# Will this change to a Trainium2 kernel pass its check?

The kernel runs 3 model parts in a row (w2v, aftf, olmo1) on the 8 cores of one Trainium2 chip. It is written with Tile and Bass and kept as a source tree under src/, which a build step joins into one file. The check builds it, runs it in the instruction-level simulator with the race detector on, and compares the outputs with a reference. The source before the change passes.

## The change

~~~diff
--- a/src/common/arena.py
+++ b/src/common/arena.py
@@ -17,7 +17,7 @@
         check(plan)
         base = nc.lookup_mloc(slab).addr
         self.t = {n: nc.alloc_sbuf_tensor_at(n, list(s), t, offset=base + o) for n, (o, s, t, _, _) in plan.items()}
-        for name, shape in (("y0_root", [1280, 1024]), ("y1_root", [512, 1024]), ("y2_root0", [256, 1024]), ("y2_root1", [256, 1024])):
+        for name, shape in (("y0_root", [1280, 1024]), ("y1_root0", [256, 1024]), ("y1_root1", [256, 1024]), ("y2_root0", [256, 1024]), ("y2_root1", [256, 1024])):
             self.t[name] = nc.dram_tensor(name, shape, BF16)
         self.pair = [nc.alloc_psum_tensor(f"pair{i}", [128, 2, 512], F32) for i in range(PAIRS)]
     def __getitem__(self, name):
--- a/src/schedule.py
+++ b/src/schedule.py
@@ -88,8 +88,8 @@
             gather(K, p.hd, p.h)
         mlp.run(K, B, (3,), (0, 1))
         fold = olmo1_fold.Fold(K, 1)
-        olmo1_fold.steps(K, fold, 8)
-    with exchange.round_of(K, 6, "p2_0_d0", "p2_0_d1", "z3_d", "pB_d0", "pB_d1", "y0_root"):
+        olmo1_fold.steps(K, fold, 6)
+    with exchange.round_of(K, 7, "p2_0_d0", "p2_0_d1", "z3_d", "pB_d0", "pB_d1", "y0_root", "y1_root0"):
         mlp.run(K, C, range(4), range(4), loads=olmo1_load.gate_up(K, "gate10", "gate11"))
         scatter(K, "p2_0_d0", "p2_0_s0")
         mlp.run(K, C, downs=range(4, 8))
@@ -97,6 +97,7 @@
         mlp.run(K, B, downs=(2, 3, 4), beside=fold, every=2)
         finish.run(K, C, ("stg2", 2))
         stores.send_stripes(K, a["y0_root"], w2v.A.stripes, a["yA"])
+        stores.send_rows(K, a["y1_root0"], a["y2"][0:32, :])
         olmo1_enter.run(K, a["y2"])
         mlp.run(K, B, downs=(5, 6))
         olmo1_enter.columns(K)
@@ -109,13 +110,13 @@
         z3()
         scatter(K, "pB_d0", "pB_s0")
         scatter(K, "pB_d1", "pB_s1")
-    names = ("p2_1_d0", "p2_1_d1", "p3_d0", "p3_d1", "y0_root", "y1_root", "y2_root0", "y2_root1")
+    names = ("p2_1_d0", "p2_1_d1", "p3_d0", "p3_d1", "y0_root", "y1_root1", "y2_root0", "y2_root1")
     with exchange.round_of(K, 8, *names):
         gateup.quarter(K, 0, olmo1_load.down(K, "dn00", "dn01"))
         for q in range(1, 4):
             gateup.quarter(K, q)
         load_(K, "olmo1_3", olmo1_load.down(K, "dn10", "dn11"))
-        stores.store(K, *stores.stripe_moves(K, a["y0_root"], w2v.A.stripes))
+        stores.store(K, *stores.stripe_moves(K, a["y0_root"], w2v.A.stripes), (K.outs[1][0:256, :], a["y1_root0"][:, :]))
         mlp.run(K, D, downs=range(8))
         scatter(K, "p2_1_d0", "p2_1_s0")
         scatter(K, "p2_1_d1", "p2_1_s1")
@@ -129,10 +130,11 @@
         down.total(K, 0)
         stores.send_rows(K, a["y2_root0"], a["y3"][:, 0:1024])
         finish.run(K, D)
-        stores.send_stripes(K, a["y1_root"], ((0, 1), (256, 1)), a["y2"])
+        stores.send_rows(K, a["y1_root1"], a["y2"][32:64, :])
         down.total(K, 1)
         stores.send_rows(K, a["y2_root1"], a["y3"][:, 1024:2048])
-    stores.store(K, (K.outs[2][:, 0:1024], a["y2_root0"][:, :]), *((K.outs[1][:, c : c + 512], a["y1_root"][:, c : c + 512]) for c in (0, 512)))
+    stores.store(K, (K.outs[2][:, 0:1024], a["y2_root0"][:, :]))
+    stores.store(K, (K.outs[1][256:512, :], a["y1_root1"][:, :]))
     stores.store(K, (K.outs[2][:, 1024:2048], a["y2_root1"][:, :]))
 def gather(K, dst, src, later=False):
     return exchange.gather(K, K.A[dst][:, :, :], K.A[src][:, :, :], later)
~~~

## Review

The change splits y1_root into two halves, sends the first half in an earlier round, and lowers olmo1_fold.steps from 8 to 6. This look at src/schedule.py is to show what runs in each round and in which order the sends, stores and rounds stand.

~~~text
$ cat -n src/schedule.py | sed -n '60,139p'
60	        mlp.run(K, A, downs=range(4, 8))
61	        pA = scatter(K, "pA_d1", "pA_s1", later=True)
62	        attend.steps(K, both, 5)
63	        olmo1_fold.steps(K, fold, 5)
64	        pA()
65	        scatter(K, "mixB_d", "mixB_s")
66	        aftf_load.cast(K)
67	    with exchange.round_of(K, 5, "x1_d", "hB_d", "mix2_d", "h2_d0", "h2_d1"):
68	        finish.run(K, A, ("stg2", 0))
69	        enter.run(K, a["yA"])
70	        project.matmuls(K, B)
71	        project.columns(K, aftf_groups.ENTER)
72	        x1 = gather(K, "x1_d", "x1_s", later=True)
73	        project.norm(K, B)
74	        project.columns(K, B)
75	        x1()
76	        gather(K, "hB_d", "hB_s")
77	        near.flip(K)
78	        olmo1_fold.steps(K, fold)
79	        warm.run(K, 12)
80	        mix.run(K, aftf_load.late(K) + olmo1_load.gate_up(K, "up11"))
81	        scatter(K, "mix2_d", "mix2_s")
82	        mlp.run(K, B, (0, 1))
83	        project.matmuls(K, P, olmo1_load.gate_up(K, "up10"))
84	        project.norm(K, P)
85	        mlp.run(K, B, (2,))
86	        for p in (C, D):
87	            project.columns(K, p)
88	            gather(K, p.hd, p.h)
89	        mlp.run(K, B, (3,), (0, 1))
90	        fold = olmo1_fold.Fold(K, 1)
91	        olmo1_fold.steps(K, fold, 8)
92	    with exchange.round_of(K, 6, "p2_0_d0", "p2_0_d1", "z3_d", "pB_d0", "pB_d1", "y0_root"):
93	        mlp.run(K, C, range(4), range(4), loads=olmo1_load.gate_up(K, "gate10", "gate11"))
94	        scatter(K, "p2_0_d0", "p2_0_s0")
95	        mlp.run(K, C, downs=range(4, 8))
96	        scatter(K, "p2_0_d1", "p2_0_s1")
97	        mlp.run(K, B, downs=(2, 3, 4), beside=fold, every=2)
98	        finish.run(K, C, ("stg2", 2))
99	        stores.send_stripes(K, a["y0_root"], w2v.A.stripes, a["yA"])
100	        olmo1_enter.run(K, a["y2"])
101	        mlp.run(K, B, downs=(5, 6))
102	        olmo1_enter.columns(K)
103	        z3 = gather(K, "z3_d", "z3_s", later=True)
104	        mlp.run(K, B, downs=(7,))
105	        mlp.run(K, D, range(4))
106	        down.residual(K)
107	        olmo1_fold.steps(K, fold)
108	        warm.run(K, 20)
109	        z3()
110	        scatter(K, "pB_d0", "pB_s0")
111	        scatter(K, "pB_d1", "pB_s1")
112	    names = ("p2_1_d0", "p2_1_d1", "p3_d0", "p3_d1", "y0_root", "y1_root", "y2_root0", "y2_root1")
113	    with exchange.round_of(K, 8, *names):
114	        gateup.quarter(K, 0, olmo1_load.down(K, "dn00", "dn01"))
115	        for q in range(1, 4):
116	            gateup.quarter(K, q)
117	        load_(K, "olmo1_3", olmo1_load.down(K, "dn10", "dn11"))
118	        stores.store(K, *stores.stripe_moves(K, a["y0_root"], w2v.A.stripes))
119	        mlp.run(K, D, downs=range(8))
120	        scatter(K, "p2_1_d0", "p2_1_s0")
121	        scatter(K, "p2_1_d1", "p2_1_s1")
122	        finish.run(K, B)
123	        stores.send_stripes(K, a["y0_root"], w2v.B.stripes, a["yB"])
124	        for c in range(4):
125	            down.part(K, c)
126	            if c % 2:
127	                scatter(K, f"p3_d{c // 2}", f"p3_s{c // 2}")
128	        stores.store(K, *stores.stripe_moves(K, a["y0_root"], w2v.B.stripes))
129	        down.total(K, 0)
130	        stores.send_rows(K, a["y2_root0"], a["y3"][:, 0:1024])
131	        finish.run(K, D)
132	        stores.send_stripes(K, a["y1_root"], ((0, 1), (256, 1)), a["y2"])
133	        down.total(K, 1)
134	        stores.send_rows(K, a["y2_root1"], a["y3"][:, 1024:2048])
135	    stores.store(K, (K.outs[2][:, 0:1024], a["y2_root0"][:, :]), *((K.outs[1][:, c : c + 512], a["y1_root"][:, c : c + 512]) for c in (0, 512)))
136	    stores.store(K, (K.outs[2][:, 1024:2048], a["y2_root1"][:, :]))
137	def gather(K, dst, src, later=False):
138	    return exchange.gather(K, K.A[dst][:, :, :], K.A[src][:, :, :], later)
139	def scatter(K, dst, src, later=False):
~~~

The change places the new send after line 99, the send of y0_root, and before olmo1_enter.run(a["y2"]), and the round opened at line 92 counts 6 exchanges, which the change makes 7. This grep is to list where round_of, send_rows, send_stripes, the y1_root tensors and the fold steps are defined and used.

~~~text
$ grep -rnE 'round_of|send_rows|send_stripes|stripe_moves|y1_root|y2_root|y0_root|"y2"|def store|class Fold|def steps' src
src/olmo1/down.py:23:            step = nc.tensor.transpose(ps[:, 32 * n : 32 * n + 32], a["y2"][0:32, 128 * n : 128 * n + 128], a["ident"][0:32, 0:32])
src/olmo1/down.py:26:        s.last(s.pe, a["y2"], a["ident"])
src/olmo1/fold.py:3:class Fold:
src/olmo1/fold.py:27:def steps(K, fold, n=None):
src/schedule.py:33:    with exchange.round_of(K, 6, "h0_1", "mixA_d", "mixB_d", "hA_d", "pA_d0", "pA_d1"):
src/schedule.py:67:    with exchange.round_of(K, 5, "x1_d", "hB_d", "mix2_d", "h2_d0", "h2_d1"):
src/schedule.py:92:    with exchange.round_of(K, 6, "p2_0_d0", "p2_0_d1", "z3_d", "pB_d0", "pB_d1", "y0_root"):
src/schedule.py:99:        stores.send_stripes(K, a["y0_root"], w2v.A.stripes, a["yA"])
src/schedule.py:100:        olmo1_enter.run(K, a["y2"])
src/schedule.py:112:    names = ("p2_1_d0", "p2_1_d1", "p3_d0", "p3_d1", "y0_root", "y1_root", "y2_root0", "y2_root1")
src/schedule.py:113:    with exchange.round_of(K, 8, *names):
src/schedule.py:118:        stores.store(K, *stores.stripe_moves(K, a["y0_root"], w2v.A.stripes))
src/schedule.py:123:        stores.send_stripes(K, a["y0_root"], w2v.B.stripes, a["yB"])
src/schedule.py:128:        stores.store(K, *stores.stripe_moves(K, a["y0_root"], w2v.B.stripes))
src/schedule.py:130:        stores.send_rows(K, a["y2_root0"], a["y3"][:, 0:1024])
src/schedule.py:132:        stores.send_stripes(K, a["y1_root"], ((0, 1), (256, 1)), a["y2"])
src/schedule.py:134:        stores.send_rows(K, a["y2_root1"], a["y3"][:, 1024:2048])
src/schedule.py:135:    stores.store(K, (K.outs[2][:, 0:1024], a["y2_root0"][:, :]), *((K.outs[1][:, c : c + 512], a["y1_root"][:, c : c + 512]) for c in (0, 512)))
src/schedule.py:136:    stores.store(K, (K.outs[2][:, 1024:2048], a["y2_root1"][:, :]))
src/common/arena.py:20:        for name, shape in (("y0_root", [1280, 1024]), ("y1_root", [512, 1024]), ("y2_root0", [256, 1024]), ("y2_root1", [256, 1024])):
src/common/exchange.py:7:def round_of(K, transfers, *filled):
src/common/stores.py:3:def send_stripes(K, dst, stripes, src):
src/common/stores.py:7:def send_rows(K, dst, src):
src/common/stores.py:9:def store(K, *moves):
src/common/stores.py:13:def stripe_moves(K, src, stripes):
src/aftf/groups.py:8:        wdn="wdn2", ps=f"p2_{h}_s", pd=f"p2_{h}_d", x="xC", y="y2",
src/aftf/plan.py:29:    "y2": (42 * KB, (64, 1024), BF16, 15, 17),
src/w2v/attend.py:96:def steps(K, attend, n):
~~~

The grep listed the definitions: round_of in src/common/exchange.py line 7, the sends and stores in src/common/stores.py. This look at src/common/stores.py is to show which queue, offsets and waits send_rows, send_stripes and store use.

~~~text
$ cat -n src/common/stores.py | sed -n '1,40p'
1	from src.common import exchange
2	from src.w2v.config import rows
3	def send_stripes(K, dst, stripes, src):
4	    def parts(rank):
5	        return [(rows(dst, first, step, 32 * rank, 32), src[32 * h : 32 * h + 32, :]) for h, (first, step) in enumerate(stripes)]
6	    exchange.to_root(K, dst, parts)
7	def send_rows(K, dst, src):
8	    exchange.to_root(K, dst, lambda rank: [(dst[32 * rank : 32 * rank + 32, :], src)])
9	def store(K, *moves):
10	    with K.tc.If(K.rank == 0):
11	        for dst, src in moves:
12	            K.nc.sync.dma_start(out=dst, in_=src)
13	def stripe_moves(K, src, stripes):
14	    return [(rows(K.outs[0], first, step, 0, 256), rows(src, first, step, 0, 256)) for first, step in stripes]
~~~

The grep listed round_of at line 7 of src/common/exchange.py, with a transfers count and filled names. This look is to show how transfers is counted, what each round waits for and what the filled names order.

~~~text
$ cat -n src/common/exchange.py | sed -n '1,70p'
1	from contextlib import contextmanager
2	from concourse import mybir
3	from concourse.replica_groups import get_cc_xor_peer_info
4	from src.common.section import whole
5	from src.common.types import CORES, GROUPS
6	@contextmanager
7	def round_of(K, transfers, *filled):
8	    outs = [whole(K.A[n]) for n in filled]
9	    with K.tc.collective(replica_groups=GROUPS, shared_outs=outs, sems=transfers) as cc:
10	        K.round = (cc, iter(cc.sems))
11	        yield
12	        assert next(K.round[1], None) is None, "the round has transfers left"
13	def send(K, dst, src, later, **how):
14	    cc, sems = K.round
15	    arrived = next(sems)
16	    with K.nc.named_scope("send_" + src.tensor.name):
17	        inc = cc.remote_dma_broadcast_einops(dst, src, remote_sem=arrived, **how)
18	        if later:
19	            return lambda: cc.wait_inc(arrived, inc, acquire=[dst], block_collective=True)
20	        cc.wait_inc(arrived, inc, acquire=[dst])
21	def gather(K, dst, src, later=False):
22	    flat = src if len(src.shape) == 2 else src.rearrange("p k t -> p (k t)")
23	    return send(K, dst, flat, later, repeat="R p c -> S p R c")
24	def scatter(K, dst, src, later=False):
25	    return send(K, dst, src, later, rearrange="R p S c -> S p R c")
26	def to_root(K, dst, parts):
27	    cc, sems = K.round
28	    arrived = next(sems)
29	    for place, src in parts(0):
30	        K.nc.sync.dma_start(out=place, in_=src)
31	    for arm in K.tc.SwitchCoreId([mybir.EngineType.Pool], n=128):
32	        rank = arm.logical % CORES
33	        if rank:
34	            peer = get_cc_xor_peer_info(arm.logical, rank)
35	            for place, src in parts(rank):
36	                cc.remote_dma(place, src, remote_sem=arrived, pid=peer.peer_pid, routing_id=peer.peer_routing_id, dma_engine_mask=peer.peer_dma_mask)
37	        else:
38	            masks = [get_cc_xor_peer_info(arm.logical + r, r).peer_dma_mask for r in range(1, CORES)]
39	            cc.wait_entry_barrier(synchronizes=[whole(dst)])
40	            cc.wait_inc(arrived, len(parts(0)) * sum(m.bit_count() for m in masks), acquire=[whole(dst)])
~~~

In src/common/exchange.py each send takes the next semaphore of the round in program order, so the new send shifts those after it and 7 matches 7 sends; in to_root the other ranks send with remote_dma and the root's arm passes arrived to cc.wait_inc. This look at src/olmo1/fold.py is to show what fold steps read, write and use when only 6 come before the round.

~~~text
$ cat -n src/olmo1/fold.py | sed -n '1,60p'
1	from src.common.section import section
2	from src.common.types import ALU
3	class Fold:
4	    def __init__(self, K, c):
5	        self.K, self.c, self.i, self.scaled, self.added = K, c, 0, [], []
6	        self.todo = [(w, k) for w in ("up", "gate") for k in range(8)]
7	    def into(self, s, _):
8	        self.s = s
9	    def step(self):
10	        if self.i < len(self.todo):
11	            self.scaled.append(self.scale(*self.todo[self.i]))
12	        if 0 < self.i <= len(self.todo):
13	            self.add(*self.todo[self.i - 1])
14	        self.i += 1
15	    def scale(self, w, k):
16	        s, a, nc = self.s, self.K.A, self.K.nc
17	        high, g, t = a[f"{w}{self.c}1"], a["vec3"], a[f"ft{self.c}{self.i % 3}"]
18	        s.last(s.dve, high, g, t)
19	        s.dve.wait(*self.added[-2:-1])
20	        return s.dve.tick(nc.vector.tensor_scalar(out=t[:, :], in0=high[:, k, :], scalar1=g[:, 8 + k : 9 + k], scalar2=None, op0=ALU.mult))
21	    def add(self, w, k):
22	        s, a, nc = self.s, self.K.A, self.K.nc
23	        low, g, t = a[f"{w}{self.c}0"], a["vec3"], a[f"ft{self.c}{(self.i - 1) % 3}"]
24	        s.dve.wait(self.scaled[self.i - 1])
25	        s.last(s.dve, low, g, t)
26	        self.added.append(s.dve.tick(nc.vector.scalar_tensor_tensor(out=low[:, k, :], in0=low[:, k, :], scalar=g[:, k : k + 1], in1=t[:, :], op0=ALU.mult, op1=ALU.add)))
27	def steps(K, fold, n=None):
28	    left = len(fold.todo) + 1 - fold.i
29	    n = left if n is None else min(n, left)
30	    if not n:
31	        return
32	    with section(K, f"fold{fold.c}{fold.i}") as s:
33	        fold.into(s, None)
34	        for _ in range(n):
35	            fold.step()
~~~

The schedule has mlp.run with beside=fold and every=2 in the round opened at line 92; the code of mlp.run has not been seen. This grep over src is to show where beside, every and the fold tiles are handled.

~~~text
$ grep -rnE 'beside|every|fold' src
src/olmo1/fold.py:27:def steps(K, fold, n=None):
src/olmo1/fold.py:28:    left = len(fold.todo) + 1 - fold.i
src/olmo1/fold.py:32:    with section(K, f"fold{fold.c}{fold.i}") as s:
src/olmo1/fold.py:33:        fold.into(s, None)
src/olmo1/fold.py:35:            fold.step()
src/schedule.py:9:from src.olmo1 import fold as olmo1_fold
src/schedule.py:55:        fold = olmo1_fold.Fold(K, 0)
src/schedule.py:56:        olmo1_fold.steps(K, fold, 10)
src/schedule.py:63:        olmo1_fold.steps(K, fold, 5)
src/schedule.py:78:        olmo1_fold.steps(K, fold)
src/schedule.py:90:        fold = olmo1_fold.Fold(K, 1)
src/schedule.py:91:        olmo1_fold.steps(K, fold, 8)
src/schedule.py:97:        mlp.run(K, B, downs=(2, 3, 4), beside=fold, every=2)
src/schedule.py:107:        olmo1_fold.steps(K, fold)
src/common/stream.py:21:def folded(K, name, src, k=8):
src/common/mlp.py:47:def run(K, p, ups=(), downs=(), beside=None, loads=(), every=1):
src/common/mlp.py:51:        if beside:
src/common/mlp.py:52:            beside.into(s, (4,))
src/common/mlp.py:57:                if beside and banks.i % every == 0:
src/common/mlp.py:58:                    beside.step()
src/aftf/load.py:2:from src.common.stream import blocked, folded
src/aftf/load.py:18:        *(folded(K, f"w{n}2", "aftf_w_" + n) for n in "kvq"),
src/aftf/load.py:19:        folded(K, "wup2", "aftf_w_mup"),
src/w2v/load.py:2:from src.common.stream import blocked, folded
src/w2v/load.py:20:    return [folded(K, f"w{n}1", "w2v_w_" + n) for n in "vkq"]
src/w2v/load.py:22:    return [blocked(K, "wo1", "w2v_w_o"), folded(K, "wup1", "w2v_w_up"), blocked(K, "wdn1", "w2v_w_down")]
~~~

Fold steps are 17 in all, scaling step i and adding step i-1 on DVE, with the first 8 on up and the next 8 on gate. This look at src/common/mlp.py is to show how many fold steps line 97 takes and what those steps wait for.

~~~text
$ cat -n src/common/mlp.py | sed -n '1,80p'
1	from src.common.section import section
2	from src.common.types import ACTF
3	def chunks(T):
4	    n = 8 if 8 * T <= 512 else 4
5	    return [(r, n) for r in range(0, 8, n)]
6	class Banks:
7	    def __init__(self, K, s):
8	        self.K, self.s, self.i, self.emptied = K, s, 0, []
9	    def take(self, n):
10	        self.s.pe.wait(*self.emptied[-2:-1] if self.i > 1 else ())
11	        self.i += 1
12	        return self.K.A.bank(6 + (self.i - 1) % 2)[:, 0:n]
13	    def give(self, mark):
14	        self.emptied.append(mark)
15	        return mark
16	def up(K, s, p, banks, tiles):
17	    nc, a, T = K.nc, K.A, p.T
18	    h, w, hid = a[p.hd], a[p.wup], a[p.hid]
19	    for j in tiles:
20	        for r0, nr in chunks(T):
21	            ps = banks.take(nr * T)
22	            for k in range(8):
23	                cols = h[:, r0 : r0 + nr, T * k : T * k + T]
24	                mm = nc.tensor.matmul(ps, lhsT=w[:, k, 128 * j : 128 * j + 128], rhs=cols, start=k == 0, stop=k == 7)
25	            s.act.wait(s.pe.tick(mm))
26	            b, out = a[p.vec][:, p.bup + j : p.bup + j + 1], hid[:, j, r0 * T : r0 * T + nr * T]
27	            s.last(s.pe, h, w)
28	            s.last(s.act, hid, a[p.vec], a.pair[3])
29	            banks.give(s.act.tick(nc.scalar.activation(out=out, in_=ps, func=ACTF.Gelu_apprx_tanh, bias=b)))
30	            yield
31	def down(K, s, p, banks, tiles):
32	    nc, a, T = K.nc, K.A, p.T
33	    w, hid = a[p.wdn], a[p.hid]
34	    s.pe.wait(*banks.emptied[-1:])
35	    for j in tiles:
36	        for r0, nr in chunks(T):
37	            ps = banks.take(nr * T)
38	            for k in range(4):
39	                mm = nc.tensor.matmul(ps, lhsT=w[:, k, 128 * j : 128 * j + 128], rhs=hid[:, k, r0 * T : r0 * T + nr * T], start=k == 0, stop=k == 3)
40	            e, copy = ((s.dve, nc.vector.tensor_copy), (s.act, nc.scalar.copy))[banks.i % 2]
41	            e.wait(s.pe.tick(mm))
42	            out = a[f"{p.ps}{j // 4}"]
43	            s.last(s.pe, w, hid)
44	            s.last(e, out, a.pair[3])
45	            banks.give(e.tick(copy(out[:, r0 : r0 + nr, T * (j % 4) : T * (j % 4) + T], ps.rearrange("p (s t) -> p s t", t=T))))
46	            yield
47	def run(K, p, ups=(), downs=(), beside=None, loads=(), every=1):
48	    a = K.A
49	    with section(K, f"mlp_{p.hid}_{len(ups)}{len(downs)}") as s:
50	        banks = Banks(K, s)
51	        if beside:
52	            beside.into(s, (4,))
53	        for steps in (up(K, s, p, banks, ups), down(K, s, p, banks, downs)):
54	            for _ in steps:
55	                if banks.i == 1:
56	                    K.stream.put(K, s, loads, (s.pe, 1))
57	                if beside and banks.i % every == 0:
58	                    beside.step()
~~~

In src/common/mlp.py a fold step runs at even banks.i, so steps 6 and 7, the last reads of up11, move to line 97. The hazard still open is whether the bytes of up11 are shared. Of the lines before line 60 of src/schedule.py, only 9, 33, 55 and 56 have been printed so far. This look is to show the first rounds, the stage and section setup, and the load_ function.

~~~text
$ cat -n src/schedule.py | sed -n '1,60p'
1	from src.aftf import enter, mix, near
2	from src.aftf import groups as aftf_groups
3	from src.aftf import load as aftf_load
4	from src.aftf import plan as aftf_plan
5	from src.common import arena, consts, exchange, finish, mlp, project, stores, warm
6	from src.common.context import Kernel
7	from src.olmo1 import down, gateup
8	from src.olmo1 import enter as olmo1_enter
9	from src.olmo1 import fold as olmo1_fold
10	from src.olmo1 import load as olmo1_load
11	from src.olmo1 import plan as olmo1_plan
12	from src.w2v import attend, load, qkv
13	from src.w2v import enter as w2v_enter
14	from src.w2v import config as w2v
15	from src.w2v import plan as w2v_plan
16	from src.w2v.groups import GROUP
17	PLAN = {**consts.PLAN, **w2v_plan.PLAN, **aftf_plan.PLAN, **olmo1_plan.PLAN}
18	def run(tc, ins, outs):
19	    nc = tc.nc
20	    with nc.sbuf_tensor("arena", [128, arena.SIZE // 4], arena.F32) as slab:
21	        K = Kernel(tc, ins, outs, arena.Arena(nc, slab, PLAN))
22	        with tc.manual_schedule():
23	            stages(K)
24	def stages(K):
25	    a, load_ = K.A, K.stream.issue
26	    A, B, (C, D), P = GROUP["A"], GROUP["B"], aftf_groups.STRIPES, aftf_groups.PROJECT
27	    load_(K, "first", load.first(K))
28	    K.read_rank()
29	    load.norm_vectors(K)
30	    consts.make(K)
31	    load_(K, "heads", load.entered(K) + load.heads(K) + aftf_load.positions(K) + load.kept(K))
32	    load.other_vectors(K)
33	    with exchange.round_of(K, 6, "h0_1", "mixA_d", "mixB_d", "hA_d", "pA_d0", "pA_d1"):
34	        load.cast(K, 0, 16)
35	        w2v_enter.run(K)
36	        gather(K, "h0_1", "h0_s")
37	        load.biases(K)
38	        load.cast(K, 16, 39)
39	        near.weigh(K)
40	        qkv.run(K, 0, load.second(K) + olmo1_load.vectors(K) + olmo1_load.gate_up(K, "up00", "up01"))
41	        load.residual(K)
42	        qkv.run(K, 1, olmo1_load.gate_up(K, "gate00"))
43	        load_(K, "olmo1_0", olmo1_load.gate_up(K, "gate01"))
44	        both = attend.Attend(K, (w2v.A, w2v.B))
45	        attend.steps(K, both, 12)
46	        scatter(K, "mixA_d", "mixA_s")
47	        olmo1_load.cast(K)
48	        attend.steps(K, both, 4)
49	        project.matmuls(K, A)
50	        project.norm(K, A)
51	        project.columns(K, A)
52	        gather(K, "hA_d", "hA_s")
53	        attend.steps(K, both, 4)
54	        warm.run(K, 24)
55	        fold = olmo1_fold.Fold(K, 0)
56	        olmo1_fold.steps(K, fold, 10)
57	        mlp.run(K, A, range(4), loads=aftf_load.vectors(K) + aftf_load.early(K))
58	        mlp.run(K, A, downs=range(4))
59	        scatter(K, "pA_d0", "pA_s0")
60	        mlp.run(K, A, downs=range(4, 8))
~~~

The fold reads up11, up10, gate11, gate10, vec3 and ft1 tiles, whose places have not been seen. This look at the head of src/olmo1/plan.py is to show where up11, gate10 and gate11 lie and for which stages.

~~~text
$ cat -n src/olmo1/plan.py | sed -n '1,24p'
1	from src.common.types import BF16, F32
2	KB = 1024
3	AT = {"gate00": 0, "gate01": 8, "up00": 46, "up01": 54, "gate10": 16, "gate11": 54, "up10": 8, "up11": 54}
4	SPAN = {"gate00": (2, 15), "up00": (2, 15), "gate01": (2, 8), "up01": (2, 8), "gate10": (11, 16), "up10": (9, 16), "gate11": (13, 15), "up11": (9, 12)}
5	DOWN = {"dn00": (70, 13), "dn01": (78, 13), "dn10": (165, 16), "dn11": (26, 16)}
6	PLAN = {
7	    **{n: (o * KB, (128, 8, 512), BF16, *SPAN[n]) for n, o in AT.items()},
8	    **{n: (o * KB, (128, 2, 2048), BF16, since, 17) for n, (o, since) in DOWN.items()},
9	    **{f"ft0{i}": ((16 + i) * KB, (128, 512), BF16, 6, 8) for i in range(3)},
10	    **{f"ft1{i}": ((102 + i) * KB, (128, 512), BF16, 9, 15) for i in range(3)},
11	    "z3_s": (67 * KB, (128, 8, 32), BF16, 15, 16),
12	    "z3_d": (135 * KB, (128, 8, 256), BF16, 11, 16),
13	    **{f"hid3_s{q}": ((62 + q) * KB, (128, 2, 256), BF16, 16, 17) for q in range(4)},
14	    "sg0": (193 * KB, (128, 256), F32, 16, 16),
15	    "sg1": (194 * KB, (128, 256), F32, 16, 16),
16	    "y1T": (66 * KB, (128, 256), BF16, 15, 17),
17	    **{f"p3_s{h}": ((102, 114)[h] * KB, (128, 8, 256), BF16, 17, 17) for h in range(2)},
18	    **{f"p3_d{h}": ((127 + 4 * h) * KB, (128, 8, 256), BF16, 16, 17) for h in range(2)},
19	    **{f"y3T{h}": ((67 * KB + 512, 66 * KB + 512)[h], (128, 256), BF16, 17, 17) for h in range(2)},
20	    "y3": (121 * KB, (32, 2048), BF16, 17, 17),
21	    "vec3": (197 * KB + 320, (128, 16), F32, 0, 15),
22	    "vec3_b": (197 * KB + 384, (128, 16), BF16, 0, 5),
23	}
~~~

src/olmo1/plan.py line 3 puts up11 and gate11 both at 54 KB, and gate11 loads at line 93, before the moved steps 6 and 7 read up11 at line 97. gate_up in src/olmo1/load.py decides which tile and which DRAM source the loads of lines 80, 83 and 93 use. This grep is to show its lines and the order in which gate10 and gate11 are put.

~~~text
$ grep -rnE . src/olmo1/load.py
1:def vectors(K):
2:    t = K.A["vec3_b"]
3:    return [(t, t[:, :].rearrange("p (h k) -> p h k", h=2), K.ins["olmo1_g_m"][:].rearrange("(h p k) -> p h k", h=2, k=8))]
4:def cast(K):
5:    K.nc.gpsimd.tensor_copy(K.A["vec3"][:, :], K.A["vec3_b"][:, :])
6:def gate_up(K, *names):
7:    loads = []
8:    for n in names:
9:        c, h, src = int(n[-2]), int(n[-1]), K.ins["olmo1_w_" + n[:-2]]
10:        rows = src[1024 * h : 1024 * h + 1024, 512 * c : 512 * c + 512]
11:        loads.append((K.A[n], K.A[n][:, :, :], rows.rearrange("(p k) n -> p k n", k=8)))
12:    return loads
13:def down(K, *names):
14:    loads = []
15:    for n in names:
16:        c, j = int(n[-2]), int(n[-1])
17:        rows = K.ins["olmo1_w_down"][512 * c : 512 * c + 512, :].rearrange("(p j) n -> p j n", j=4)
18:        loads.append((K.A[n], K.A[n][:, :, :], rows[:, 2 * j : 2 * j + 2, :]))
19:    return loads
~~~

src/olmo1/load.py shows gate11 filled whole from olmo1_w_gate. The hazard of up11 under gate11 hangs on how Tile orders sections over placed tensors. This grep over docs is to list lines on the same bytes, sharing, reading another tensor's memory and detectors of unwritten reads.

~~~text
$ grep -rnE 'same bytes|share[sd]? (the )?(bytes|memory|address)|alloc_sbuf_tensor_at|last writ|overwritten|other tensor|another tensor|uninitiali|manual_schedule' docs
(library or docs, not printed)
~~~

The docs grep pointed to docs/trainium-docs/programming-models/02-tile.md, among others to line 154: for critical sections with done=, two tensors that alloc_sbuf_tensor_at put on common bytes under different names count as aliases (not one for which the kernel builds its own SBTensorHandle), and outside a critical section's body and at its edges Tile orders their accesses as it would overlapping ones to a single tensor. This look is to show how Tile orders a read of up11 after gate11 is written.

~~~text
$ cat -n docs/trainium-docs/programming-models/02-tile.md | sed -n '142,182p'
(library or docs, not printed)
~~~

By 02-tile.md line 154, for critical sections with done=, aliases under different names are ordered like one tensor outside a section's body and at its edges. The load of gate11 and the read of up11 at line 97 stand in different sections, so the read would likely follow the load. The overlap itself is settled by src/olmo1/plan.py line 3.

## Verdict

1. The change splits y1_root, sends y2 rows 0:32 in the round opened at line 92, and cuts the fold steps of src/schedule.py line 91 from 8 to 6.
2. Fold step i scales item i: items 0 to 7 read up11, later ones gate11 (src/olmo1/fold.py lines 6 and 17). Before, eight steps read up11 completely before line 93.
3. src/olmo1/plan.py line 3 puts up11 and gate11 both at 54 KB; line 4 ends up11 at stage 12. Line 93 of src/schedule.py loads gate11 whole (src/olmo1/load.py line 11).
4. Now steps 6 and 7 read up11 slices 6 and 7 at line 97, after that load. By 02-tile.md line 154, aliases under different names are ordered like one tensor at the edges of sections, and these two accesses stand in different sections; so likely no race or cycle arises, but the bytes are gate11's. This weighs most and should fire: bad read. If the simulator does not track the owner, wrong values would follow; that remains open.
5. Semaphores: the round opened at line 92 has 2 scatters, 2 root sends, z3 and 2 pB scatters, 2+2+1+2=7, matching the new count (src/common/exchange.py line 12).

Forecast: bad read.

## The check

~~~text
tile_stack_w2v_aftf_olmo1.py: 37 modules, 1237 lines
E   concourse.bass_interp.WorkerFailure: Worker process crashed during simulation: 1 (exit code 1), 3 (exit code 1), 4 (exit code 1), 5 (exit code 1), 6 (exit code 1), 7 (exit code 1), 8 (exit code 1)
E   Worker 1 raised RuntimeError: Attempt to read data for sbuf tensor timed_kernel/up11_208 (id: 121) accessed memory that's potentially conflicting with
E     - timed_kernel/gate11_206 (debug: Some(OpDebugInfo(OpDebugInfoData { op_name: None, tensorizer_id: None, filename: Some("tile_stack_w2v_aftf_olmo1.py"), lineno: Some(395), bass_funcname: Some("common_arena__Arena.__init__"), kernel_name: Some("test_tile_stack_w2v_aftf_olmo1:timed_kernel"), 
E    [len(self.mem_ids) = 149]
E   caused by RuntimeError: in instruction I-2169: OpDebugInfo(OpDebugInfoData { op_name: None, tensorizer_id: None, filename: Some("tile_stack_w2v_aftf_olmo1.py"), lineno: Some(741), bass_funcname: Some("olmo1_fold__Fold.scale"), kernel_name: Some("test_tile_stack_w2v_aftf_olmo1:timed_kernel/mlp_hidB_03"), 
E   (The other workers' errors are in this exception's `raised`, and on stderr.)
1 failed
~~~

## Finding the cause

The run named up11 and gate11 at Fold.scale in section mlp_hidB_03, the run of src/schedule.py line 97, so a bad read fired there. This grep is to show the step counts and the loads of up11 and gate11 as they now stand.

~~~text
$ grep -rnE 'olmo1_fold|gate11|up11|beside=fold' src
src/olmo1/plan.py:3:AT = {"gate00": 0, "gate01": 8, "up00": 46, "up01": 54, "gate10": 16, "gate11": 54, "up10": 8, "up11": 54}
src/olmo1/plan.py:4:SPAN = {"gate00": (2, 15), "up00": (2, 15), "gate01": (2, 8), "up01": (2, 8), "gate10": (11, 16), "up10": (9, 16), "gate11": (13, 15), "up11": (9, 12)}
src/schedule.py:9:from src.olmo1 import fold as olmo1_fold
src/schedule.py:55:        fold = olmo1_fold.Fold(K, 0)
src/schedule.py:56:        olmo1_fold.steps(K, fold, 10)
src/schedule.py:63:        olmo1_fold.steps(K, fold, 5)
src/schedule.py:78:        olmo1_fold.steps(K, fold)
src/schedule.py:80:        mix.run(K, aftf_load.late(K) + olmo1_load.gate_up(K, "up11"))
src/schedule.py:90:        fold = olmo1_fold.Fold(K, 1)
src/schedule.py:91:        olmo1_fold.steps(K, fold, 6)
src/schedule.py:93:        mlp.run(K, C, range(4), range(4), loads=olmo1_load.gate_up(K, "gate10", "gate11"))
src/schedule.py:97:        mlp.run(K, B, downs=(2, 3, 4), beside=fold, every=2)
src/schedule.py:108:        olmo1_fold.steps(K, fold)
~~~

The grep showed up11 loaded at line 80, fold.steps(6) at line 91, gate11 loaded at line 93 and the beside run at line 97 of src/schedule.py. Does a count of 8, with the early send of y1_root0 kept, pass the check?

The message says that Fold.scale, in section mlp_hidB_03, read up11 where the bytes were last written through gate11. src/olmo1/plan.py line 3 puts both at 54 KB. Fold.step scales item i, and items 0 to 7 read up11 (src/olmo1/fold.py line 6). With olmo1_fold.steps(K, fold, 6) at line 91 of src/schedule.py, only items 0 to 5 are scaled before line 93 loads gate11. Items 6 and 7 are then scaled beside the run of line 97, from gate11's bytes. The lowered count at line 91 set this off; 8 scales all of up11 before the load.

~~~diff
--- a/src/schedule.py
+++ b/src/schedule.py
@@ -88,7 +88,7 @@
             gather(K, p.hd, p.h)
         mlp.run(K, B, (3,), (0, 1))
         fold = olmo1_fold.Fold(K, 1)
-        olmo1_fold.steps(K, fold, 6)
+        olmo1_fold.steps(K, fold, 8)
     with exchange.round_of(K, 7, "p2_0_d0", "p2_0_d1", "z3_d", "pB_d0", "pB_d1", "y0_root", "y1_root0"):
         mlp.run(K, C, range(4), range(4), loads=olmo1_load.gate_up(K, "gate10", "gate11"))
         scatter(K, "p2_0_d0", "p2_0_s0")
~~~

The check likely passes: items 0 to 7 read up11 at line 91 before gate11 is loaded at line 93, and the early send of y1_root0 stays. Queue blocking by the added send and store is the part not worked through.

~~~text
tile_stack_w2v_aftf_olmo1.py: 37 modules, 1237 lines
Relative error of output 0 in the simulator: 3.564e-03
Relative error of output 1 in the simulator: 4.760e-03
Relative error of output 2 in the simulator: 5.818e-03
1 passed
~~~

## Why

In src/olmo1/plan.py, up11 and gate11 share the bytes at 54 KB. Step i of Fold 1 scales item i while items last, and items 0 to 7 read up11. With olmo1_fold.steps(K, fold, 6) at line 91 of src/schedule.py, items 6 and 7 were left until after line 93, which loads gate11. Worker 1 raised in Fold.scale, in section mlp_hidB_03, the run of line 97, on a read of up11 potentially conflicting with gate11. Restoring 8 at line 91, with the early send of y1_root0 and the seventh transfer kept, passed; that count is all that differs between the two runs.

In these runs, the kernel passed where all eight slices of up11 were scaled before the load of gate11 onto the same bytes, and failed where two were left until after it.

Read before the verdict: src/schedule.py:60-139, src/common/stores.py:1-40, src/common/exchange.py:1-70, src/olmo1/fold.py:1-60, src/common/mlp.py:1-80, src/schedule.py:1-60, src/olmo1/plan.py:1-24, docs/trainium-docs/programming-models/02-tile.md:142-182.
